# Will this change to a Trainium2 kernel pass its check?

The kernel runs 3 model parts in a row (whispe, codegen350, persimmon) on the 8 cores of one Trainium2 chip. It is written with Tile and Bass and kept as a source tree under src/, which a build step joins into one file. The check builds it, runs it in the instruction-level simulator with the race detector on, and compares the outputs with a reference. The source before the change passes.

## The change

~~~diff
--- a/src/codegen350/qkv.py
+++ b/src/codegen350/qkv.py
@@ -7,7 +7,7 @@
     nc, h, scratch, raw = k.nc, hidden(k, "e.h0", 64), k.take("c.turn"), k.take("c.raw")
     ps = [k.banks.f32(f"c_{x}", bank + i) for i, x in enumerate("qkv")]
     for kb in range(8):
-        scale_block(k, h, kb, k["c.ga"], k["c.ba"])
+        k.live["c.arrived"] = scale_block(k, h, kb, k["c.ga"], k["c.ba"])
         for i, x in enumerate("qkv"):
             nc.tensor.matmul(ps[i][:, 0, :], lhsT=k[f"c.w{x}"][:, kb, :], rhs=h[:, :, kb, :], start=kb == 0, stop=kb == 7)
     for i, x in enumerate("qkv"):
--- a/src/common/ffn.py
+++ b/src/common/ffn.py
@@ -1,7 +1,7 @@
 from src.common.types import ALU, PARTS, SLICE
 def scale_block(k, h, kb, gain, bias):
     at = h[:, :, kb, :]
-    k.nc.vector.tensor_scalar(
+    return k.nc.vector.tensor_scalar(
         out=at, in0=at, scalar1=gain[:, kb : kb + 1], scalar2=bias[:, kb : kb + 1], op0=ALU.mult, op1=ALU.add
     )
 def up(k, name, h, w, hid, bank, group, emit, before=None, later=False):
--- /dev/null
+++ b/src/common/order.py
@@ -0,0 +1,5 @@
+from concourse import mybir
+def behind(k, later, earlier, why):
+    sync = mybir.DependencyInfo(mybir.DependencyClass.Sync, mybir.DependencyReason.DATA)
+    k.tc.add_manual_dep(later.ins, earlier.ins.name, sync, reason=why)
+
--- a/src/common/stream.py
+++ b/src/common/stream.py
@@ -1,4 +1,5 @@
 from dataclasses import dataclass
+from src.common.order import behind
 RING = 12
 @dataclass(frozen=True)
 class Load:
@@ -9,6 +10,11 @@
     def __init__(self, kit):
         self.kit, self.count = kit, 0
         self.sems = [kit.tc.alloc_semaphore(f"stream{i}") for i in range(RING)]
+    def run_behind(self, loads, earlier):
+        k = self.kit
+        for one in loads:
+            dma = k.nc.sync.dma_start(out=one.view(k.take(one.buffer)), in_=one.source(k.ins))
+            behind(k, dma, earlier, "keeps the queues free for an exchange")
     def run(self, loads):
         k = self.kit
         for one in loads:
--- a/src/persimmon/plan.py
+++ b/src/persimmon/plan.py
@@ -4,7 +4,7 @@
 SHARDS = {"persimmon_w_up": (None, AXES), "persimmon_b_up": (AXES,), "persimmon_w_down": (AXES, None)}
 WEIGHTS = [
     *(Buffer(f"p.wup{i}", (128, 4, 1024), BF16, "w.qkv", "p.up") for i in range(4)),
-    *(Buffer(f"p.wdn{i}", (128, 2, 2048), BF16, "w.attend", "p.down") for i in range(4)),
+    *(Buffer(f"p.wdn{i}", (128, 2, 2048), BF16, ("w.up", "c.qkv")[i // 2], "p.down") for i in range(4)),
 ]
 WORK = [
     Buffer("p.z", (64, 1024), BF16, "p.norm", "p.norm"),
--- a/src/schedule.py
+++ b/src/schedule.py
@@ -46,14 +46,15 @@
     for one in (w_up.load, c_up.load, p_up.load):
         one(k)
     w_attend.prepare(k)
-    k.local_rows(k.take_rows("w.xl", w.MINE), k.ins["whispe_x"], w.TILES)
-    for one in (c_rotary.load, p_norm.load):
-        one(k)
+    k.take_rows("w.xl", w.MINE)
     k.consts.late()
 def run(k):
     w_norm.run(k, w_qkv.Projections(k).step)
     k.stream.run(p_plan.UP_LOADS)
-    w_attend.run(k, lambda: k.stream.run(p_plan.DOWN_LOADS))
+    k.local_rows(k["w.xl"], k.ins["whispe_x"], w.TILES)
+    c_rotary.load(k)
+    p_norm.load(k)
+    w_attend.run(k)
     k.consts.selectors()
     w_out.prepare(k)
     w_out.project(k, w.LEAD, 2)
@@ -66,6 +67,7 @@
     w_out.send(k, w.TRAIL, 4, "e.h1", "w.hl1")
     c_rotary.tables(k)
     w_up.run(k, w.LEAD, "e.h0", 4, 2)
+    k.stream.run_behind(p_plan.DOWN_LOADS[:2], k["w.arrived0"])
     w_down.run(k, LEAD, (0, 2, 4, 6), lambda j: j != 0 and w_down.send(k, 0 if j == 1 else j, j + 1))
     w_up.run(k, w.TRAIL, "e.h1", 0, 4, later=True)()
     k.nc.scalar.preload_act_table_set(EXP_SET)
@@ -80,6 +82,7 @@
     k.take_rows("c.y", c.MINE.stop)
     warm(k, 7, 16)
     c_qkv.project(k, 4)
+    k.stream.run_behind(p_plan.DOWN_LOADS[2:], k["c.arrived"])
     store_lead = c_up.run(k, c.LEAD, 0)
     c_qkv.values(k, 7)
     w_hand.total(k, w.TRAIL, TRAIL, 2)
--- a/src/whispe/attend.py
+++ b/src/whispe/attend.py
@@ -32,13 +32,12 @@
         for h in range(2):
             a.scores(i, h)
             yield
-def run(k, behind_values):
+def run(k):
     a = k["w.att"]
     k.take("w.mix")
     for n, _ in enumerate(scores(a, 0)):
         if n:
             qkv.values(k, n - 1, 3 + n)
-    behind_values()
     a.max_row(0)
     fills = [(h, pair) for pair in range(3) for h in range(2)]
     for c in range(3):
--- a/src/whispe/ffn_up.py
+++ b/src/whispe/ffn_up.py
@@ -11,8 +11,8 @@
     h = hidden(k, landing, rows.stop - rows.start)
     def emit(m, out, pre):
         k.nc.scalar.activation(out=out, in_=pre, func=ACT.Gelu_apprx_tanh, bias=k["w.bup"][:, m : m + 1])
+    def before(kb):
+        k.live[f"w.arrived{rows.start}"] = scale_block(k, h, kb, k["w.gm"], k["w.bm"])
     positions = k["w.hid"][:, :, 8 * rows.start : 8 * rows.stop]
-    return up(
-        k, "w_up", h, k["w.wup"], positions, bank, group, emit, lambda kb: scale_block(k, h, kb, k["w.gm"], k["w.bm"]), later
-    )
+    return up(k, "w_up", h, k["w.wup"], positions, bank, group, emit, before, later)
 
~~~

## Review

The diff moves the p.wdn loads behind w.arrived0 and c.arrived and gives the p.wdn buffers new first phases "w.up" and "c.qkv". This look, from the names in the diff, asks where p.wdn, DOWN_LOADS, the live table and the stream are used, and what places the buffers.

~~~text
$ grep -rnE 'p\.wdn|DOWN_LOADS|UP_LOADS|\.live\b|stream\.|w\.xl|local_rows|take_rows|def take|WEIGHTS|RING' src
src/schedule.py:36:    weights = [*w_plan.WEIGHTS, *c_plan.WEIGHTS, *p_plan.WEIGHTS]
src/schedule.py:43:    k.stream.small(k.nc.scalar, group)
src/schedule.py:45:    k.stream.run(w_plan.LOADS + c_plan.LOADS)
src/schedule.py:49:    k.local_rows(k.take_rows("w.xl", w.MINE), k.ins["whispe_x"], w.TILES)
src/schedule.py:55:    k.stream.run(p_plan.UP_LOADS)
src/schedule.py:56:    w_attend.run(k, lambda: k.stream.run(p_plan.DOWN_LOADS))
src/schedule.py:72:    k.take_rows("w.y", w.MINE)
src/schedule.py:80:    k.take_rows("c.y", c.MINE.stop)
src/common/params.py:12:    out = k.live[name] = k.small.tile(shape, dtype, name=name.replace(".", "_"), bufs=1)
src/common/landing.py:15:        k.live[name] = k.nc.dram_tensor(name.replace(".", "_"), list(shape), BF16, addr_space="Shared")
src/common/kit.py:15:    def take(self, name):
src/common/kit.py:16:        self.live[name] = self.arena.take(name)
src/common/kit.py:17:        return self.live[name]
src/common/kit.py:18:    def take_rows(self, name, used):
src/common/kit.py:23:        return self.live[name]
src/common/kit.py:24:    def local_rows(self, tile, source, tiles):
src/common/arena.py:40:    def take(self, name):
src/common/stream.py:2:RING = 12
src/common/stream.py:11:        self.sems = [kit.tc.alloc_semaphore(f"stream{i}") for i in range(RING)]
src/common/stream.py:15:            tile = k.live.get(one.buffer) or k.take(one.buffer)
src/common/stream.py:16:            sem = self.sems[self.count % RING]
src/whispe/ffn_down.py:4:    if "w.part" not in k.live:
src/whispe/ffn_up.py:9:    if "w.hid" not in k.live:
src/whispe/hand_over.py:7:    k.live[f"w.total{rows.start}"] = ps = k.banks.f32("w_sum", bank, 2)
src/whispe/plan.py:9:WEIGHTS = [
src/whispe/plan.py:19:    Buffer("w.xl", (128, 1024), BF16, "start", "w.out"),
src/whispe/out_proj.py:14:        k.take_rows(name, MINE)
src/whispe/out_proj.py:17:    k.live[f"w.sum{rows.start}"] = ps = k.banks.f32("w_out", bank, 2)
src/whispe/out_proj.py:21:        nc.tensor.matmul(out, lhsT=k.consts.ident[:, rows], rhs=k["w.xl"][:, cols], start=False, stop=False)
src/whispe/attend.py:11:    k.live["w.att"] = Attention(k, "w", TOKENS, False, BANKS)
src/persimmon/down.py:9:            pairs = [(k["p.hid"][:, m, :], k[f"p.wdn{m // 2}"][:, m % 2, cols]) for m in range(8)]
src/persimmon/norm_in.py:8:        t = k.live[f"p.{x}m"] = k.small.tile([PARTS, 2, BLOCKS], BF16, name=f"p_{x}m", bufs=1)
src/persimmon/plan.py:5:WEIGHTS = [
src/persimmon/plan.py:7:    *(Buffer(f"p.wdn{i}", (128, 2, 2048), BF16, "w.attend", "p.down") for i in range(4)),
src/persimmon/plan.py:25:    return Load(f"p.wdn{i}", whole, lambda ins: ins["persimmon_w_down"].rearrange("(m p) n -> p m n", p=128)[:, 2 * i : 2 * i + 2, :])
src/persimmon/plan.py:26:UP_LOADS = [_up(i) for i in range(4)]
src/persimmon/plan.py:27:DOWN_LOADS = [_down(i) for i in range(4)]
src/codegen350/down.py:4:    if "c.part" not in k.live:
src/codegen350/ffn_up.py:9:    if "c.hid" not in k.live:
src/codegen350/hand_over.py:7:    k.live[f"c.total{rows.start}"] = ps = k.banks.f32("c_sum", bank, 2)
(44 lines in all)
~~~

The list shows that src/schedule.py lines 36 to 80 hold the weights list, the stream runs and the row takes. The diff edits the same file in three hunks. What is the whole order of phases and takes in that file, and how is the arena built?

~~~text
$ cat -n src/schedule.py | sed -n '1,80p'
1	from src.codegen350 import attend as c_attend
2	from src.codegen350 import config as c
3	from src.codegen350 import down as c_down
4	from src.codegen350 import ffn_up as c_up
5	from src.codegen350 import hand_over as c_hand
6	from src.codegen350 import norm_in as c_norm
7	from src.codegen350 import plan as c_plan
8	from src.codegen350 import qkv as c_qkv
9	from src.codegen350 import rotary as c_rotary
10	from src.common import landing
11	from src.common.norms import EXP_SET
12	from src.common.transpose import warm
13	from src.persimmon import down as p_down
14	from src.persimmon import ffn_up as p_up
15	from src.persimmon import finish as p_finish
16	from src.persimmon import norm_in as p_norm
17	from src.persimmon import plan as p_plan
18	from src.whispe import attend as w_attend
19	from src.whispe import config as w
20	from src.whispe import ffn_down as w_down
21	from src.whispe import ffn_up as w_up
22	from src.whispe import hand_over as w_hand
23	from src.whispe import norm_in as w_norm
24	from src.whispe import out_proj as w_out
25	from src.whispe import plan as w_plan
26	from src.whispe import qkv as w_qkv
27	STAGES = (
28	    "start", "w.norm", "w.qkv", "w.values", "w.attend", "w.out", "w.up", "w.down", "w.hand", "c.norm", "w.late", "c.qkv", "w.last",
29	    "c.attend", "c.up", "c.down", "c.hand", "p.norm", "c.late", "p.up", "p.down", "p.finish", "end",
30	)
31	LEAD, TRAIL = range(4), range(4, 6)
32	C_LEAD, C_TRAIL = range(2, 4), range(2)
33	def shards():
34	    return {**w_plan.SHARDS, **c_plan.SHARDS, **p_plan.SHARDS}
35	def buffers(tables):
36	    weights = [*w_plan.WEIGHTS, *c_plan.WEIGHTS, *p_plan.WEIGHTS]
37	    return [*tables, *landing.BUFFERS, *weights, *w_plan.WORK, *c_plan.WORK, *p_plan.WORK]
38	def load(k):
39	    group = []
40	    w_norm.load(k)
41	    for one in (w_qkv.load, w_out.load, w_hand.load, c_norm.load, c_hand.load, p_finish.load):
42	        one(k, group)
43	    k.stream.small(k.nc.scalar, group)
44	    k.nc.scalar.preload_act_table_set(EXP_SET)
45	    k.stream.run(w_plan.LOADS + c_plan.LOADS)
46	    for one in (w_up.load, c_up.load, p_up.load):
47	        one(k)
48	    w_attend.prepare(k)
49	    k.local_rows(k.take_rows("w.xl", w.MINE), k.ins["whispe_x"], w.TILES)
50	    for one in (c_rotary.load, p_norm.load):
51	        one(k)
52	    k.consts.late()
53	def run(k):
54	    w_norm.run(k, w_qkv.Projections(k).step)
55	    k.stream.run(p_plan.UP_LOADS)
56	    w_attend.run(k, lambda: k.stream.run(p_plan.DOWN_LOADS))
57	    k.consts.selectors()
58	    w_out.prepare(k)
59	    w_out.project(k, w.LEAD, 2)
60	    warm(k, 7, 10)
61	    w_out.norm(k, w.LEAD)
62	    w_out.send(k, w.LEAD, 4, "e.h0", "w.hl0")
63	    w_out.project(k, w.TRAIL, 0)
64	    warm(k, 7, 10)
65	    w_out.norm(k, w.TRAIL)
66	    w_out.send(k, w.TRAIL, 4, "e.h1", "w.hl1")
67	    c_rotary.tables(k)
68	    w_up.run(k, w.LEAD, "e.h0", 4, 2)
69	    w_down.run(k, LEAD, (0, 2, 4, 6), lambda j: j != 0 and w_down.send(k, 0 if j == 1 else j, j + 1))
70	    w_up.run(k, w.TRAIL, "e.h1", 0, 4, later=True)()
71	    k.nc.scalar.preload_act_table_set(EXP_SET)
72	    k.take_rows("w.y", w.MINE)
73	    w_hand.total(k, w.LEAD, LEAD, 2)
74	    c_norm.norm(k)
75	    w_down.run(k, TRAIL, (4, 6), lambda j: None)
76	    c_norm.send(k, 0)
77	    w_down.send(k, 4, 6)
78	    w_hand.store(k, w.LEAD)
79	    c_attend.prepare(k)
80	    k.take_rows("c.y", c.MINE.stop)
~~~

The lines printed give the stage order and the run order up to line 80, but not the rest of the run nor the arena. From src/common/arena.py line 40 in the list: how does the arena place a buffer by its phases, and what does take wait on or check?

~~~text
$ cat -n src/common/arena.py | sed -n '1,70p'
1	from dataclasses import dataclass
2	from concourse import mybir
3	ALIGN = 64
4	LIMIT = 190 * 1024
5	@dataclass(frozen=True)
6	class Buffer:
7	    name: str
8	    shape: tuple
9	    dtype: object
10	    born: str
11	    dies: str
12	    @property
13	    def size(self):
14	        n = 4 if self.dtype == mybir.dt.float32 else 2
15	        for d in self.shape[1:]:
16	            n *= d
17	        return -(-n // ALIGN) * ALIGN
18	def pack(buffers, stages):
19	    at = {s: i for i, s in enumerate(stages)}
20	    placed, where = [], {}
21	    for b in buffers:
22	        lo, hi = at[b.born], at[b.dies]
23	        assert lo <= hi, f"{b.name} dies before it is born"
24	        busy = sorted((o, o + s) for o, s, l, h in placed if l <= hi and lo <= h)
25	        spot = 0
26	        for start, end in busy:
27	            if start - spot >= b.size:
28	                break
29	            spot = max(spot, end)
30	        assert spot + b.size <= LIMIT, f"{b.name}: no room at {spot} for {b.size} bytes"
31	        assert b.name not in where, f"{b.name} is listed twice"
32	        placed.append((spot, b.size, lo, hi))
33	        where[b.name] = spot
34	    return where
35	class Arena:
36	    def __init__(self, pool, buffers, stages):
37	        self.pool = pool
38	        self.buffers = {b.name: b for b in buffers}
39	        self.where = pack(buffers, stages)
40	    def take(self, name):
41	        b = self.buffers[name]
42	        return self.pool.tile(list(b.shape), b.dtype, offset=self.where[name], name=name.replace(".", "_"))
~~~

The first results show the stage names and the run order to line 80 of src/schedule.py, and the diff adds a late load at its third hunk. What comes after line 80, and does the reader p_down come after both late loads?

~~~text
$ cat -n src/schedule.py | sed -n '80,125p'
80	    k.take_rows("c.y", c.MINE.stop)
81	    warm(k, 7, 16)
82	    c_qkv.project(k, 4)
83	    store_lead = c_up.run(k, c.LEAD, 0)
84	    c_qkv.values(k, 7)
85	    w_hand.total(k, w.TRAIL, TRAIL, 2)
86	    w_hand.store(k, w.TRAIL)
87	    w_hand.to_rank0(k, w.LEAD, LEAD)
88	    w_hand.to_rank0(k, w.TRAIL, TRAIL)
89	    c_attend.maxima(k, 1)
90	    c_attend.run(k, 1)
91	    store_lead()
92	    c_down.run(k, C_LEAD, (4, 6))
93	    k.nc.scalar.preload_act_table_set(EXP_SET)
94	    c_attend.maxima(k, 0)
95	    c_attend.run(k, 0)
96	    c_hand.total(k, c.LEAD, C_LEAD, 0)
97	    p_norm.norm(k)
98	    store_trail = c_up.run(k, c.TRAIL, 2)
99	    p_norm.send(k, 4)
100	    c_hand.store(k, c.LEAD)
101	    store_trail()
102	    c_down.run(k, C_TRAIL, (4, 6))
103	    p_up.prepare(k)
104	    p_up.run(k, (0,))
105	    c_hand.total(k, c.TRAIL, C_TRAIL, 6)
106	    c_hand.store(k, c.TRAIL)
107	    p_up.run(k, (1,))
108	    c_hand.to_rank0(k, c.LEAD, C_LEAD)
109	    c_hand.to_rank0(k, c.TRAIL, C_TRAIL)
110	    p_down.run(k)
111	    p_finish.run(k)
~~~

The arena takes first-fit offsets from the stages and hands the offset to the pool; p_down runs at line 110, after both late loads. The list points to src/common/kit.py lines 15 to 24. What do take, take_rows and local_rows do to w.xl, and which queue do they use?

~~~text
$ cat -n src/common/kit.py | sed -n '1,60p'
1	from dataclasses import dataclass, field
2	@dataclass
3	class Kit:
4	    tc: object
5	    nc: object
6	    ins: dict
7	    outs: list
8	    arena: object
9	    banks: object
10	    small: object
11	    stream: object = None
12	    exchange: object = None
13	    consts: object = None
14	    live: dict = field(default_factory=dict)
15	    def take(self, name):
16	        self.live[name] = self.arena.take(name)
17	        return self.live[name]
18	    def take_rows(self, name, used):
19	        tile = self.take(name)
20	        self.nc.vector.memset(tile[used:, :], 0.0)
21	        return tile
22	    def __getitem__(self, name):
23	        return self.live[name]
24	    def local_rows(self, tile, source, tiles):
25	        from concourse import bass
26	        pid = self.nc.sync.partition_id()
27	        view = source.rearrange("(j s t) n -> j s t n", s=8, t=16)
28	        for j in range(tiles):
29	            self.nc.sync.dma_start(out=tile[16 * j : 16 * (j + 1), :], in_=view[j, bass.ds(pid, 1), :, :].rearrange("o t n -> (o t) n"))
~~~

take_rows places the tile and clears rows on the vector engine; local_rows issues the w.xl copies on nc.sync after reading the partition id there. The diff adds run_behind without a semaphore beside Stream.run. From src/common/stream.py: how does the old run tie its semaphores to its loads, and who clears or waits on them?

~~~text
$ cat -n src/common/stream.py | sed -n '1,50p'
1	from dataclasses import dataclass
2	RING = 12
3	@dataclass(frozen=True)
4	class Load:
5	    buffer: str
6	    view: object
7	    source: object
8	class Stream:
9	    def __init__(self, kit):
10	        self.kit, self.count = kit, 0
11	        self.sems = [kit.tc.alloc_semaphore(f"stream{i}") for i in range(RING)]
12	    def run(self, loads):
13	        k = self.kit
14	        for one in loads:
15	            tile = k.live.get(one.buffer) or k.take(one.buffer)
16	            sem = self.sems[self.count % RING]
17	            self.count += 1
18	            with k.tc.tile_critical(name=f"load_{one.buffer}", done={(sem, 16): [tile]}):
19	                k.nc.sync.dma_start(out=one.view(tile), in_=one.source(k.ins)).then_inc(sem, 16)
20	    def small(self, queue, group):
21	        k, sem = self.kit, self.kit.tc.alloc_semaphore("small_loads")
22	        tiles = list({id(t): t for t, _, _ in group}.values())
23	        with k.tc.tile_critical(name="small_loads", done={(sem, 16 * len(group)): tiles}):
24	            for _, to, source in group:
25	                queue.dma_start(out=to, in_=source).then_inc(sem, 16)
26	def blocked(name):
27	    return lambda ins: ins[name].rearrange("(p k) n -> p k n", k=8)
28	def tall(name):
29	    return lambda ins: ins[name].rearrange("(m p) n -> p m n", p=128)
30	def whole(t):
31	    return t[:]
~~~

The stream lines show that a ring semaphore is raised by 16 per load on nc.sync, and that the new loads would use none of them. The diff binds w.arrived to the scale_block result inside the before hook of up. From the src/common/ffn.py hunk: in which order does up run its hook, and which position gives the last scale_block?

~~~text
$ cat -n src/common/ffn.py | sed -n '1,50p'
1	from src.common.types import ALU, PARTS, SLICE
2	def scale_block(k, h, kb, gain, bias):
3	    at = h[:, :, kb, :]
4	    k.nc.vector.tensor_scalar(
5	        out=at, in0=at, scalar1=gain[:, kb : kb + 1], scalar2=bias[:, kb : kb + 1], op0=ALU.mult, op1=ALU.add
6	    )
7	def up(k, name, h, w, hid, bank, group, emit, before=None, later=False):
8	    stores = []
9	    blocks, rows = h.shape[2], h.shape[3]
10	    n = 8 * rows
11	    per = 512 // n
12	    for first in range(0, hid.shape[1], group):
13	        ps = k.banks.f32(name, bank + first // per, group // per)
14	        at = [ps[:, i // per, n * (i % per) : n * (i % per + 1)] for i in range(group)]
15	        for kb in range(blocks):
16	            if before and first == 0:
17	                before(kb)
18	            for i, m in enumerate(range(first, first + group)):
19	                k.nc.tensor.matmul(
20	                    at[i], lhsT=w[:, kb, PARTS * m : PARTS * (m + 1)], rhs=h[:, :, kb, :],
21	                    start=kb == 0 and i % per == 0, stop=kb == blocks - 1, skip_group_check=per > 1,
22	                )
23	        for i, m in enumerate(range(first, first + group)):
24	            own = hid[:, m, :].rearrange("p (j s t) -> p s j t", s=8, t=SLICE)
25	            stores.append((m, own, at[i].rearrange("p (s j t) -> p s j t", s=8, t=SLICE)))
26	        if not later:
27	            while stores:
28	                emit(*stores.pop(0))
29	    def store():
30	        for one in stores:
31	            emit(*one)
32	    return store
33	def down_tile(k, name, bank, pairs, j, out):
34	    for n in range(out.shape[1] // 512):
35	        ps, at = k.banks.f32(name, bank + n), slice(512 * n, 512 * (n + 1))
36	        for i, (left, right) in enumerate(pairs):
37	            k.nc.tensor.matmul(
38	                ps[:, 0, :], lhsT=left[:, PARTS * j : PARTS * (j + 1)], rhs=right[:, at], start=i == 0, stop=i == len(pairs) - 1
39	            )
40	        if n % 2:
41	            k.nc.scalar.copy(out=out[:, at], in_=ps[:, 0, :])
42	        else:
43	            k.nc.vector.tensor_copy(out=out[:, at], in_=ps[:, 0, :])
~~~

The hook runs in the first group for each kb, so the last kb stays in the live table; up holds no critical block. The later first phases of p.wdn let other buffers share those bytes. From Buffer in the persimmon hunk: which buffers with which sizes and phases does src declare, and what are LEAD and TRAIL?

~~~text
$ grep -rnE 'Buffer\(|^(MINE|TILES|LEAD|TRAIL|TOKENS|SLICE|AXES)\b' src
src/main.py:14:    Buffer("k.ident", (128, 128), BF16, "start", "end"),
src/main.py:15:    Buffer("k.select", (128, 6, 96), BF16, "start", "end"),
src/main.py:16:    Buffer("k.swap", (128, 128), BF16, "start", "end"),
src/main.py:17:    Buffer("k.mask_q", (128, 128), BF16, "start", "end"),
src/main.py:18:    Buffer("k.mask_k", (128, 128), BF16, "start", "end"),
src/main.py:19:    Buffer("k.ones", (128, 512), BF16, "start", "end"),
src/main.py:20:    Buffer("k.rows", ROWS_SHAPE, BF16, "start", "end"),
src/schedule.py:31:LEAD, TRAIL = range(4), range(4, 6)
src/common/landing.py:4:    Buffer("e.mix", (128, 768), BF16, "start", "end"),
src/common/landing.py:5:    Buffer("e.h0", (128, 4096), BF16, "start", "end"),
src/common/landing.py:6:    Buffer("e.h1", (128, 2048), BF16, "start", "end"),
src/common/landing.py:7:    Buffer("e.got", (128, 6144), BF16, "start", "end"),
src/common/types.py:10:SLICE = 16
src/common/types.py:11:AXES = ("core_a", "core_b", "hbm")
src/whispe/config.py:1:TOKENS = 768
src/whispe/config.py:2:TILES = TOKENS // 128
src/whispe/config.py:4:LEAD = slice(0, 64)
src/whispe/config.py:5:TRAIL = slice(64, 96)
src/whispe/config.py:6:MINE = 96
src/whispe/plan.py:10:    Buffer("w.wq", (128, 8, 128), BF16, "start", "w.qkv"),
src/whispe/plan.py:11:    Buffer("w.wk", (128, 8, 128), BF16, "start", "w.qkv"),
src/whispe/plan.py:12:    Buffer("w.wv", (128, 8, 128), BF16, "start", "w.values"),
src/whispe/plan.py:13:    Buffer("w.wo", (128, 8, 1024), BF16, "start", "w.out"),
src/whispe/plan.py:14:    Buffer("w.wup", (128, 8, 512), BF16, "start", "w.late"),
src/whispe/plan.py:15:    Buffer("w.wdn", (128, 4, 1024), BF16, "start", "w.late"),
src/whispe/plan.py:18:    Buffer("w.x", (128, 6, 1024), BF16, "start", "w.norm"),
src/whispe/plan.py:19:    Buffer("w.xl", (128, 1024), BF16, "start", "w.out"),
src/whispe/plan.py:20:    Buffer("w.junk", (128, 1024), BF16, "start", "w.norm"),
src/whispe/plan.py:21:    Buffer("w.h", (128, 8, 768), BF16, "w.norm", "w.values"),
src/whispe/plan.py:22:    Buffer("w.q", (128, 2, 768), BF16, "start", "w.attend"),
src/whispe/plan.py:23:    Buffer("w.k", (128, 2, 768), BF16, "start", "w.attend"),
src/whispe/plan.py:24:    Buffer("w.v", (128, 2, 6, 128), BF16, "start", "w.attend"),
src/whispe/plan.py:25:    Buffer("w.p", (128, 2, 2, 6, 256), BF16, "w.attend", "w.attend"),
src/whispe/plan.py:26:    Buffer("w.mix", (128, 768), BF16, "w.attend", "w.out"),
src/whispe/plan.py:27:    Buffer("w.hi", (128, 1024), BF16, "w.out", "w.last"),
src/whispe/plan.py:28:    Buffer("w.lo", (128, 1024), BF16, "w.out", "w.last"),
src/whispe/plan.py:29:    Buffer("w.z", (96, 1024), BF16, "w.out", "w.out"),
src/whispe/plan.py:30:    Buffer("w.hl0", (128, 8, 64), BF16, "w.out", "w.late"),
src/whispe/plan.py:31:    Buffer("w.hl1", (128, 8, 32), BF16, "w.out", "w.late"),
src/whispe/plan.py:32:    Buffer("w.hid", (128, 4, 768), BF16, "w.up", "w.late"),
(80 lines in all)
~~~

The list gives the whispe buffers up to w.hid and the landing tiles, and LEAD starts at row 0, so the key w.arrived0 is set by the lead run. The output stopped before the codegen350 buffers, whose weights are packed ahead of p.wdn. What sizes and phases does src/codegen350/plan.py, named in the schedule imports, give them?

~~~text
$ cat -n src/codegen350/plan.py | sed -n '1,50p'
1	from src.common.arena import Buffer
2	from src.common.stream import Load, blocked, tall, whole
3	from src.common.types import AXES, BF16
4	SHARDS = {
5	    "codegen350_w_q": (None, AXES), "codegen350_w_k": (None, AXES), "codegen350_w_v": (None, AXES),
6	    "codegen350_w_o": (AXES, None), "codegen350_w_up": (None, AXES), "codegen350_b_up": (AXES,),
7	    "codegen350_w_down": (AXES, None),
8	}
9	WEIGHTS = [
10	    Buffer("c.wq", (128, 8, 128), BF16, "start", "c.qkv"),
11	    Buffer("c.wk", (128, 8, 128), BF16, "start", "c.qkv"),
12	    Buffer("c.wv", (128, 8, 128), BF16, "start", "c.qkv"),
13	    Buffer("c.wo", (128, 1024), BF16, "start", "c.late"),
14	    Buffer("c.wup", (128, 8, 512), BF16, "start", "c.late"),
15	    Buffer("c.wdn", (128, 4, 1024), BF16, "start", "c.late"),
16	    Buffer("c.cos", (128, 512), BF16, "start", "c.qkv"),
17	    Buffer("c.sin", (128, 512), BF16, "start", "c.qkv"),
18	]
19	WORK = [
20	    Buffer("c.angle", (128, 2, 4, 16), BF16, "start", "w.out"),
21	    Buffer("c.wide", (128, 2, 4, 128), BF16, "w.out", "w.out"),
22	    Buffer("c.z", (64, 1024), BF16, "c.norm", "c.norm"),
23	    Buffer("c.hl", (128, 8, 64), BF16, "c.norm", "c.attend"),
24	    Buffer("c.raw", (128, 3, 512), BF16, "c.qkv", "c.qkv"),
25	    Buffer("c.turn", (128, 4, 512), BF16, "c.qkv", "c.qkv"),
26	    Buffer("c.q", (128, 2, 512), BF16, "w.late", "c.late"),
27	    Buffer("c.k", (128, 2, 512), BF16, "w.late", "c.late"),
28	    Buffer("c.v", (128, 2, 4, 128), BF16, "w.late", "c.late"),
29	    Buffer("c.p", (128, 2, 2, 4, 256), BF16, "c.attend", "c.late"),
30	    Buffer("c.mix", (128, 512), BF16, "c.attend", "c.late"),
31	    Buffer("c.hid", (128, 4, 512), BF16, "c.up", "c.late"),
32	    Buffer("c.part", (128, 4, 1024), BF16, "c.down", "c.late"),
33	    Buffer("c.y", (128, 1024), BF16, "w.late", "p.finish"),
34	]
35	LOADS = [
36	    Load("c.wq", whole, blocked("codegen350_w_q")),
37	    Load("c.wk", whole, blocked("codegen350_w_k")),
38	    Load("c.wv", whole, blocked("codegen350_w_v")),
39	    Load("c.wup", whole, blocked("codegen350_w_up")),
40	    Load("c.wo", whole, lambda ins: ins["codegen350_w_o"][:, :]),
41	    Load("c.wdn", whole, tall("codegen350_w_down")),
42	]
~~~

The codegen350 lines with first fit put p.wdn0 and p.wdn1 on w.wq, w.wk, w.wv and w.wo, p.wdn2 and p.wdn3 on w.wo, w.wup and w.wdn, w.p exactly on w.h, w.hid on w.wo, c.wide on w.wk and w.wv. Hazards: early takes, late reads, blocked sync, dependency call. Where is each buffer taken?

~~~text
$ grep -rnE '\.take\(|add_manual_dep|DependencyInfo|nc\.sync|tile_critical|w\.(hl|z|w[a-z]+)"' src
src/common/landing.py:13:        k.take(b.name)
src/common/kit.py:16:        self.live[name] = self.arena.take(name)
src/common/kit.py:19:        tile = self.take(name)
src/common/kit.py:26:        pid = self.nc.sync.partition_id()
src/common/kit.py:29:            self.nc.sync.dma_start(out=tile[16 * j : 16 * (j + 1), :], in_=view[j, bass.ds(pid, 1), :, :].rearrange("o t n -> (o t) n"))
src/common/stream.py:15:            tile = k.live.get(one.buffer) or k.take(one.buffer)
src/common/stream.py:18:            with k.tc.tile_critical(name=f"load_{one.buffer}", done={(sem, 16): [tile]}):
src/common/stream.py:19:                k.nc.sync.dma_start(out=one.view(tile), in_=one.source(k.ins)).then_inc(sem, 16)
src/common/stream.py:23:        with k.tc.tile_critical(name="small_loads", done={(sem, 16 * len(group)): tiles}):
src/common/consts.py:8:        self.ident = kit.take("k.ident")
src/common/consts.py:11:        self.ones = kit.take("k.ones")
src/common/consts.py:13:        kit.take("k.rows")
src/common/consts.py:23:            nc.gpsimd.memset(k.take(name)[:], 0.0)
src/common/consts.py:25:        self.swap = k.take("k.swap")
src/common/consts.py:33:        self.select = k.take("k.select")
src/common/finish.py:19:        k.nc.sync.dma_start(out=view[first + i], in_=box[:, lo : lo + SLICE, :])
src/whispe/ffn_down.py:5:        k.take("w.part")
src/whispe/ffn_down.py:6:    pairs = [(k["w.hid"][:, m, :], k["w.wdn"][:, m, :]) for m in range(4)]
src/whispe/ffn_up.py:10:        k.take("w.hid")
src/whispe/ffn_up.py:16:        k, "w_up", h, k["w.wup"], positions, bank, group, emit, lambda kb: scale_block(k, h, kb, k["w.gm"], k["w.bm"]), later
src/whispe/norm_in.py:9:    x = k.take("w.x")
src/whispe/norm_in.py:12:        (k.nc.sync, k.nc.scalar)[i % 2].dma_start(out=x[:, i, :], in_=src[:, i, :])
src/whispe/norm_in.py:40:    k.take("w.h")
src/whispe/norm_in.py:41:    k.take("w.junk")
src/whispe/plan.py:10:    Buffer("w.wq", (128, 8, 128), BF16, "start", "w.qkv"),
src/whispe/plan.py:11:    Buffer("w.wk", (128, 8, 128), BF16, "start", "w.qkv"),
src/whispe/plan.py:12:    Buffer("w.wv", (128, 8, 128), BF16, "start", "w.values"),
src/whispe/plan.py:13:    Buffer("w.wo", (128, 8, 1024), BF16, "start", "w.out"),
src/whispe/plan.py:14:    Buffer("w.wup", (128, 8, 512), BF16, "start", "w.late"),
src/whispe/plan.py:15:    Buffer("w.wdn", (128, 4, 1024), BF16, "start", "w.late"),
src/whispe/plan.py:29:    Buffer("w.z", (96, 1024), BF16, "w.out", "w.out"),
src/whispe/plan.py:37:    Load("w.wk", whole, blocked("whispe_w_k")),
src/whispe/plan.py:38:    Load("w.wq", whole, blocked("whispe_w_q")),
src/whispe/plan.py:39:    Load("w.wv", whole, blocked("whispe_w_v")),
src/whispe/plan.py:40:    Load("w.wo", whole, tall("whispe_w_o")),
src/whispe/plan.py:41:    Load("w.wup", whole, blocked("whispe_w_up")),
src/whispe/plan.py:42:    Load("w.wdn", whole, tall("whispe_w_down")),
src/whispe/out_proj.py:12:    k.take("w.z")
src/whispe/out_proj.py:16:    nc, wo, mixg = k.nc, k["w.wo"], mixed(k, rows.start, rows.stop)
src/whispe/out_proj.py:25:    normalize(k, k["w.z"], k[f"w.sum{rows.start}"], rows)
(63 lines in all)
~~~

The part list showed takes of w.x, w.h and w.hid in their own phases and landing tiles taken together, but no take of w.p. First fit moves w.p onto the bytes of w.h, live while values run. Which line takes w.p, and which lines take c.wide?

~~~text
$ grep -rnE '[ .(]take\b[^(]|class Attention|import Attention|Attention\(|\.take\(f|c\.(wide|angle)"|"w\.(p|h|q|mix)"|\}\.p\b|self\.p\b|a\.p\b' src
src/common/attention.py:5:class Attention:
src/common/attention.py:8:        self.q, self.kk, self.v, self.p = (k[f"{tag}.{x}"] for x in "qkvp")
src/common/attention.py:54:        out = self.p[:, c % 2, h, 2 * pair : 2 * pair + 2, :].rearrange("p a n -> p (a n)")
src/common/attention.py:70:                    out[:, h, lo:], lhsT=self.v[:, h, i, :], rhs=self.p[:, c % 2, h, i, lo:], start=i == 0, stop=i == last
src/whispe/norm_in.py:27:    x, h, cols = k["w.x"], k["w.h"], slice(half * HALF, (half + 1) * HALF)
src/whispe/norm_in.py:40:    k.take("w.h")
src/whispe/plan.py:21:    Buffer("w.h", (128, 8, 768), BF16, "w.norm", "w.values"),
src/whispe/plan.py:22:    Buffer("w.q", (128, 2, 768), BF16, "start", "w.attend"),
src/whispe/plan.py:25:    Buffer("w.p", (128, 2, 2, 6, 256), BF16, "w.attend", "w.attend"),
src/whispe/plan.py:26:    Buffer("w.mix", (128, 768), BF16, "w.attend", "w.out"),
src/whispe/attend.py:1:from src.common.attention import Attention
src/whispe/attend.py:9:        k.take(f"w.{x}")
src/whispe/attend.py:10:    k.take("w.p")
src/whispe/attend.py:11:    k.live["w.att"] = Attention(k, "w", TOKENS, False, BANKS)
src/whispe/attend.py:16:    side = k["w.mix"][:, : 8 * 64] if lead else k["w.mix"][:, 8 * 64 :]
src/whispe/attend.py:21:    src = k["w.mix"][:, 8 * rows.start : 8 * rows.stop]
src/whispe/attend.py:37:    k.take("w.mix")
src/whispe/qkv.py:17:            k.nc.tensor.matmul(ps, lhsT=k[f"w.w{x}"][:, kb, :], rhs=k["w.h"][:, kb, cols], start=kb == 0, stop=kb == 7)
src/whispe/qkv.py:25:    nc, v, h = k.nc, k["w.v"], k["w.h"]
src/codegen350/plan.py:20:    Buffer("c.angle", (128, 2, 4, 16), BF16, "start", "w.out"),
src/codegen350/plan.py:21:    Buffer("c.wide", (128, 2, 4, 128), BF16, "w.out", "w.out"),
src/codegen350/attend.py:7:        k.take(f"c.{x}")
src/codegen350/attend.py:9:    k.live["c.att"] = Attention(k, "c", TOKENS, True, BANKS)
src/codegen350/attend.py:16:    a.p = k["c.p"]
src/codegen350/rotary.py:4:    angle = k.take("c.angle")
src/codegen350/rotary.py:8:    nc, angle, wide = k.nc, k["c.angle"], k.take("c.wide")
src/codegen350/rotary.py:19:        nc.vector.tensor_copy(out=k.take(f"c.{x}")[:], in_=ps[:].rearrange("p a b -> p (a b)"))
~~~

w.p is taken at src/whispe/attend.py line 10, ahead of Attention at line 11 and of run, likely in prepare, called at src/schedule.py line 48; w.h is taken at src/whispe/norm_in.py line 40, likely under line 54. c.wide is taken with the tables. What does Tile do when a tile lands on a live one?

~~~text
$ grep -rnE '[Dd]ead ?lock|overlap.*(tile|offset)|(tile|offset).*overlap|[Rr]eleas|offset=|stale|older tile|previous tile' docs
(library or docs, not printed)
~~~

Per docs/trainium-docs/programming-models/02-tile.md line 48, a tile placed with offset= is held back when it is first written, for the end of use of tiles that were written before it on the same bytes, so the early take of w.p alone harms nothing. Line 62 there adds a deadlock when one instruction reads a tile and writes a different tile that shares its bytes; none was found, though unread lines remain. The remaining question is whether first writes follow the old readers and whether the new dependency is accepted.

## Verdict

1. The change gates p.wdn on scale_block and shifts first-fit placement; the ring semaphores leave these loads, and w.xl copies move behind UP_LOADS. Offsets below count from the end of the landing tiles.
2. p.wdn0 and p.wdn1 take 0-16384, over w.wq, w.wk, w.wv, part of w.wo, w.mix, w.z and c.wide. Schedule lines 54-67 place their users earlier. w.mix users inside the exchange were not read.
3. p.wdn2 and p.wdn3 take 16384-32768, over w.wo, w.wup, w.wdn and w.hid. Their matmuls belong to lines 59-75, before line 82.
4. Greatest risk: w.p now takes 100352-112640, exactly w.h. It is taken early (whispe/attend.py line 10), but Tile orders by first write. attention.py line 54 forms the written view; the diff shows values running before max_row. The old p.wdn0 lay on w.h's bytes right after those values, and that kernel passed. A bad read or deadlock is unlikely.
5. w.xl has its own bytes at 98304 until w.out; its row clear stays in load and its copies precede w_out.
6. The loads on nc.sync wait for scale_block on e.h0; each scale_block they wait for stands after a send into e.h0 in schedule.py (line 62 before line 68, line 76 before line 82). The exchange's queues were not read, so a blocked queue stays open, weighed low.
7. The key w.arrived0 matches LEAD starting at 0. The add_manual_dep signature was not read: open, weighed low.

Forecast: passes.

## The check

~~~text
tile_stack_whispe_codegen350_persimmon.py: 41 modules, 1198 lines
Relative error of output 0 in the simulator: 3.464e-03
Relative error of output 1 in the simulator: 4.918e-03
Relative error of output 2 in the simulator: 5.700e-03
1 passed
~~~

## What the pass rests on

The changed kernel passed, with output errors of 3.464e-03, 4.918e-03 and 5.700e-03. The docs search pointed to docs/trainium-docs/programming-models/02-tile.md lines 48 to 62. If p.wdn2 and p.wdn3 were loaded before the last reads of w.wup, w.wdn and w.hid, what does that page say happens to such a later read?

~~~text
$ cat -n docs/trainium-docs/programming-models/02-tile.md | sed -n '44,90p'
(library or docs, not printed)
~~~

Line 48 of that page answers that, among tiles placed with offset=, the one written first keeps its bytes through its last use, so a load placed too early might merely wait. A tile on the bytes of p.wdn that is first written after the load would instead wait for p_down. The first phase "w.up" keeps such tiles off p.wdn0 where their declared phases overlap its own. Where are c.z and w.part declared, taken and used?

~~~text
$ grep -rnE '"c\.z"|"w\.part"|"w\.y"|p\.wdn|run_behind' src
src/schedule.py:70:    k.stream.run_behind(p_plan.DOWN_LOADS[:2], k["w.arrived0"])
src/schedule.py:74:    k.take_rows("w.y", w.MINE)
src/schedule.py:85:    k.stream.run_behind(p_plan.DOWN_LOADS[2:], k["c.arrived"])
src/common/stream.py:13:    def run_behind(self, loads, earlier):
src/whispe/ffn_down.py:4:    if "w.part" not in k.live:
src/whispe/ffn_down.py:5:        k.take("w.part")
src/whispe/ffn_down.py:8:        down_tile(k, "w_down", banks[n % len(banks)], pairs, j, k["w.part"][:, j, :])
src/whispe/ffn_down.py:11:    part = k["w.part"][:, lo:hi, :].rearrange("p a b -> p (a b)")
src/whispe/hand_over.py:11:    k.nc.scalar.copy(out=k["w.y"][rows, :], in_=k[f"w.total{rows.start}"][rows].rearrange("p a b -> p (a b)"))
src/whispe/hand_over.py:13:    collect(k, k["e.rows0"], k["w.y"][rows, :], rows, k.outs[0], tiles.start, len(tiles))
src/whispe/plan.py:33:    Buffer("w.part", (128, 6, 1024), BF16, "w.down", "w.late"),
src/whispe/plan.py:34:    Buffer("w.y", (128, 1024), BF16, "w.hand", "c.late"),
src/persimmon/down.py:9:            pairs = [(k["p.hid"][:, m, :], k[f"p.wdn{m // 2}"][:, m % 2, cols]) for m in range(8)]
src/persimmon/plan.py:7:    *(Buffer(f"p.wdn{i}", (128, 2, 2048), BF16, ("w.up", "c.qkv")[i // 2], "p.down") for i in range(4)),
src/persimmon/plan.py:25:    return Load(f"p.wdn{i}", whole, lambda ins: ins["persimmon_w_down"].rearrange("(m p) n -> p m n", p=128)[:, 2 * i : 2 * i + 2, :])
src/codegen350/norm_in.py:10:    normalize(k, k.take("c.z"), k["w.total0"], MINE)
src/codegen350/norm_in.py:13:    turn_rows(k, "c_turn", bank, own, k["c.z"], MINE, lambda half: k.exchange.gather_blocks(to, own[:], half))
src/codegen350/hand_over.py:8:    reduce_rows(k, ps[rows], [(j, partial(k, "e.got", 1024 * j, 1024)) for j in tiles], rows, "c.bdn", (k["w.y"],))
src/codegen350/plan.py:22:    Buffer("c.z", (64, 1024), BF16, "c.norm", "c.norm"),
~~~

The lines show c.z taken and first written inside src/codegen350/norm_in.py lines 10 to 13, and p.wdn declared with two first phases at src/persimmon/plan.py line 7. The patch delays the first phase of p.wdn0 and p.wdn1 to "c.qkv" while their load stays at src/schedule.py line 70. Does the placement then still hold?

The first phase "w.up" of p.wdn0 and p.wdn1 reserves their bytes from the run_behind at src/schedule.py line 70 onward. With "c.qkv" for all four, first fit puts c.z, which lives in c.norm, at offset 0 after the landing tiles, inside p.wdn0 at 0-8192. c.z is first written after that load, so its write must wait for the last use of p.wdn0 in p_down. That use likely needs c.z through the codegen350 results, which closes a cycle that Tile's scheduler should report at the build.

~~~diff
--- a/src/persimmon/plan.py
+++ b/src/persimmon/plan.py
@@ -4,7 +4,7 @@
 SHARDS = {"persimmon_w_up": (None, AXES), "persimmon_b_up": (AXES,), "persimmon_w_down": (AXES, None)}
 WEIGHTS = [
     *(Buffer(f"p.wup{i}", (128, 4, 1024), BF16, "w.qkv", "p.up") for i in range(4)),
-    *(Buffer(f"p.wdn{i}", (128, 2, 2048), BF16, ("w.up", "c.qkv")[i // 2], "p.down") for i in range(4)),
+    *(Buffer(f"p.wdn{i}", (128, 2, 2048), BF16, "c.qkv", "p.down") for i in range(4)),
 ]
 WORK = [
     Buffer("p.z", (64, 1024), BF16, "p.norm", "p.norm"),
~~~

A deadlock that Tile's scheduler reports at the build: the write of c.z likely waits for the release of p.wdn0, whose last reader in p_down stands behind c.z.

~~~text
tile_stack_whispe_codegen350_persimmon.py: 41 modules, 1198 lines
E   concourse.bass_interp.DeadlockException: Deadlock detected!
E   Tile c_z_1090 (needed by I-1101, InstTensorScalarPtr from src/common/norms.py:41) is waiting for a slot of tag 'offset=33408 bytes=2048 bufs=1 align_bytes=32' of pool 'arena' (bufs=1); live tiles on the bytes of that tag's free slots: p_wdn0_968.
E   If tiles on the same bytes must be live at the same time, give one of them other bytes, for example with offset= or a larger ring window.
Core 0 deadlocked waiting for tile slot c_z_1090 (space=SB, bytes=262144, tag=Some("offset=33408 bytes=2048 bufs=1 align_bytes=32_arena_95")) in I-1101
(cores stuck: [0]; every core's waits and its program are in check.log)
1 failed
~~~

## Why

pack in src/common/arena.py can share bytes between buffers whose declared phases do not overlap. In src/persimmon/plan.py the change declares p.wdn0 and p.wdn1 from "w.up", and src/schedule.py issues their loads after w_up.run for LEAD, before c_norm.norm; that kernel passed. With only their first phase delayed to "c.qkv", Tile's scheduler reported a deadlock at the build: c_z waited for a slot on bytes where p_wdn0 was live, and p_down.run, which reads p.wdn0, stands later in src/schedule.py. That bears out the first pair's phase; the runs do not isolate the run_behind dependency, the second pair's phase or the moved w.xl copies. In these runs the kernel held with a declared first phase of p.wdn0 no later than its load's place in the schedule, and failed with a later one.

Read before the verdict: src/schedule.py:1-80, src/common/arena.py:1-70, src/schedule.py:80-125, src/common/kit.py:1-60, src/common/stream.py:1-50, src/common/ffn.py:1-50, src/codegen350/plan.py:1-50.
